# Will this change to a Trainium2 kernel pass its check?

The kernel runs 3 model parts in a row (loftr, wavlm, wan) on the 8 cores of one Trainium2 chip. It is written with Tile and Bass and kept as a source tree under src/, which a build step joins into one file. The check builds it, runs it in the instruction-level simulator with the race detector on, and compares the outputs with a reference. The source before the change passes.

## The change

~~~diff
--- a/src/loftr/attention.py
+++ b/src/loftr/attention.py
@@ -1,5 +1,6 @@
 from src.common.exchange import SWAP_COLUMNS
 from src.common.types import ACT, ALU, BF16, PART
+from src.common.warm import NS
 from src.loftr.config import FLOOR, TILES
 from src.loftr.qkv import GROUPS, Qkv, biases
 HEADS = ((0, slice(0, 64)), (1, slice(64, 128)))
@@ -116,6 +117,7 @@
     q.values(2)
     a.divide(0)
     a.values(1)
+    k.warm.fill(2 * NS)
     a.scores(2)
     a.roots(1)
     a.states(2)
--- a/src/loftr/config.py
+++ b/src/loftr/config.py
@@ -12,6 +12,6 @@
 )
 OWN_VECTORS = (("loftr_b_q", 1, 128, own_heads), ("loftr_b_k", 1, 128, own_heads))
 ROW_BIASES = ("b_o", "b_mdown", "b_mup")
-N_ROWS = 4
+N_ROWS = 128
 SHARDS = {}
 
--- a/src/loftr/load.py
+++ b/src/loftr/load.py
@@ -13,6 +13,7 @@
         k.nc.sync.dma_start(out=tile[:], in_=k.ins["loftr_x"][PART * i : PART * i + PART, :])
 def rows(k, batch):
     k.live["loftr.x"] = x = k.sbuf("loftr.x")
+    k.nc.gpsimd.memset(x[:], 0.0)
     for i in range(TILES):
         batch.add(x, x[CHUNK * i : CHUNK * i + CHUNK, :], k.ins["loftr_x"][own_tokens(k.pids[batch.queue], i), :])
 def small(k, batch):
--- a/src/loftr/mlp.py
+++ b/src/loftr/mlp.py
@@ -5,6 +5,7 @@
 from src.common.pipe import copy
 from src.common.transpose import columns_with_gain, rows_to_columns
 from src.common.types import ACT, ALU, BF16
+from src.common.warm import NS
 from src.loftr.config import EPS, N_ROWS, ROW_BIASES, TILES, TOKENS
 CHUNKS = (slice(0, 384), slice(384, 768))
 def row_index(name):
@@ -15,9 +16,10 @@
     t["loftr.x2_ps"] = banks = [k.psum([TOKENS, 384]) for _ in CHUNKS]
     for ps, at in zip(banks, CHUNKS):
         pick, row = row_bias(k, rows, N_ROWS, row_index("b_o"), at.start, at.stop, TOKENS)
-        started = accumulate(nc, ps[:], [(pick, row), (k.consts.ident[0:TOKENS, 0:TOKENS], x[:, at])], stop=False)
+        started = accumulate(nc, ps[:], [(pick, row), (k.consts.ident[:, 0:TOKENS], x[:, at])], stop=False)
     k.mark("loftr.mix + 1 us", started)
     start_up(k)
+    k.warm.fill(5 * NS)
     raw = k.small("ln80_raw", [TOKENS, 2, nc.vector.BN_STATS_DIM])
     for n, (ps, at) in enumerate(zip(banks, CHUNKS)):
         accumulate(nc, ps[:], [(mix[:, i, :], w[:, i, at]) for i in range(6)], start=False)
--- a/src/loftr/plan.py
+++ b/src/loftr/plan.py
@@ -12,7 +12,7 @@
     Buf("loftr.b_v", (128,), BF16, "start", "loftr.attn"),
     Buf("loftr.causal", (128,), BF16, "start", "loftr.attn"),
     Buf("loftr.x_all", (D,), BF16, "start", "loftr.attn", bufs=TILES),
-    Buf("loftr.x", (D,), BF16, "start", "loftr.out", rows=TOKENS),
+    Buf("loftr.x", (D,), BF16, "start", "loftr.out"),
     Buf("loftr.junk", (D,), BF16, "loftr.qkv", "loftr.qkv"),
     Buf("loftr.hT", (6, TILES * PART), BF16, "loftr.qkv", "loftr.attn"),
     Buf("loftr.e", (256,), F32, "loftr.qkv", "loftr.attn", bufs=4),
--- a/src/schedule.py
+++ b/src/schedule.py
@@ -31,7 +31,7 @@
         batch("tables", "sync", other_tables, wavlm_load.positions), fill(1),
     ),
     "loftr.up": (tables(GELU), mlp.up),
-    "loftr.down": (mlp.down, tables(LOGS), mlp.rows, turn_vectors, wavlm_load.gains, rope.tables),
+    "loftr.down": (mlp.down, tables(LOGS), mlp.rows, turn_vectors, wavlm_load.gains, rope.tables, fill(0.43)),
     "wavlm.qkv": (
         load("wavlm.w_o", "wavlm.w_up", "wavlm.w_down", "wan.w_mod/a", "wan.w_ck"), wavlm_qkv.qkv,
     ),
@@ -47,7 +47,7 @@
     ),
     "wavlm.mlp": (wavlm_mlp.mlp, close, opened("wan.x"), tables(LOGS)),
     "wan.mod": (
-        memory.values, load("wan.w_mod:1/b", "wan.w_v", "wan.w_up|0", "wan.w_up|2"), memory.key_roots, memory.scale_keys,
+        memory.values, load("wan.w_mod:1/b", "wan.w_v", "wan.w_up|0", "wan.w_up|2"), memory.key_roots, memory.scale_keys, fill(0.65),
     ),
     "wan.memory": (),
     "wavlm.reduce": (step(wavlm_mlp.reduce, fold.gain_and_bias),),
@@ -70,16 +70,16 @@
     "wan.rope": (rope.query_scale,),
     "wan.attn": (wan_attention.attend,),
     "wan.gates": (
-        arrived("wan.cv_hbm", "wan.ck_hbm"), load("wan.w_cq|1", "wan.w_cq|3"), memory.fetch, close,
-        load("wan.w_co|0", "wan.w_co|2", "wan.w_co|1", "wan.w_co|3", "wan.w_up|3"),
-        opened("wan.h2"), mod.gate2, step(mod.gain, 4), fill(1),
+        mod.gate2, arrived("wan.cv_hbm", "wan.ck_hbm"), load("wan.w_cq|1", "wan.w_cq|3"), memory.fetch, close,
+        load("wan.w_co|0", "wan.w_co|2", "wan.w_co|1", "wan.w_co|3", "wan.w_up|3", "wan.w_down"),
+        opened("wan.h2"), step(mod.gain, 4), fill(1),
     ),
     "wan.out": (wan_out.out_projection,),
     "wan.queries": (cross.queries,),
     "wan.cross": (cross.cross,),
     "wan.crossout": (wan_out.cross_out,),
     "wan.gather": (
-        wan_out.gather_rows, close, fetched("wan.h2b"), load("wan.w_down"),
+        wan_out.gather_rows, close, fetched("wan.h2b"),
         opened("wan.parts"), mlp.send_output, enter.send_output, tables(GELU),
         mod.gate5, wan_mlp.bias_rows, fill(2.2),
     ),
--- a/src/wan/load.py
+++ b/src/wan/load.py
@@ -7,8 +7,8 @@
     Load("wan.w_mod:1/b", share=(768, 3072), gate="wavlm.parts + 3 us"), Load("wan.w_v", own=256), Load("wan.w_up|0"), Load("wan.w_up|2"),
     Load("wan.w_o|0", gate="wan.xT"), Load("wan.w_o|1", piece=768),
     Load("wan.w_o|2", gate="wan.stat_q_all"), Load("wan.w_o|3"), Load("wan.w_cq|0"), Load("wan.w_cq|2", piece=768), Load("wan.w_up|1"),
-    Load("wan.w_cq|1", gate="wan.mix_all"), Load("wan.w_cq|3"), *(Load(f"wan.w_co|{q}") for q in (0, 2, 1, 3)),
-    Load("wan.w_up|3"), Load("wan.w_down", rows=HTILE),
+    Load("wan.w_cq|1", gate="wan.mix + 1 us"), Load("wan.w_cq|3"), *(Load(f"wan.w_co|{q}") for q in (0, 2, 1, 3)),
+    Load("wan.w_up|3"), Load("wan.w_down", rows=HTILE, piece=384),
 ]
 def small(k, batch):
     nc, ins, t = k.nc, k.ins, k.live
--- a/src/wan/mod.py
+++ b/src/wan/mod.py
@@ -44,7 +44,9 @@
                 for part in (high, low):
                     lhs = part[:, f : f + 1].to_broadcast([128, TOKENS])
                     k.nc.tensor.matmul(ps[p, n, :], lhs, k.consts.ident, start=part is high, stop=part is low)
-        k.nc.vector.tensor_copy(gate[:, 384 * c : 384 * c + 384], ps[:].rearrange("p n c -> p (n c)"))
+        one = k.nc.vector.tensor_copy(gate[:, 384 * c : 384 * c + 384], ps[:].rearrange("p n c -> p (n c)"))
+        if c == 0:
+            k.mark("wan.mix + 1 us", one)
 def gate5(k):
     high, low = _two_parts(k, 5)
     k.live["wan.gate5"] = gate = k.sbuf("wan.gate5")
--- a/src/wan/plan.py
+++ b/src/wan/plan.py
@@ -16,7 +16,7 @@
     *quarters("cq", D, *[("wan.qk", "wan.queries"), ("wan.gates", "wan.queries")] * 2),
     *quarters("co", D, *[("wan.gates", "wan.crossout")] * 4),
     *quarters("up", HIDDEN, *[(first, "wan.up") for first in ("wan.mod", "wan.qk", "wan.mod", "wan.gates")]),
-    Buf("wan.w_down", (HTILES, D), BF16, "wan.gather", "wan.down"),
+    Buf("wan.w_down", (HTILES, D), BF16, "wan.gates", "wan.down"),
 ]
 EARLY = [
     Buf("wan.rows", (D,), BF16, "start", "wan.reduce"),
--- a/src/wavlm/attention.py
+++ b/src/wavlm/attention.py
@@ -28,6 +28,7 @@
         for head in range(2):
             for key in range(2):
                 k.nc.tensor.transpose(turned[:, head, key, :], p[:, head, key * 128 : (key + 1) * 128], k.consts.ident)
+        k.warm.fill(2 * NS if u == 3 else 0)
     def copy(self, u):
         b, i = divmod(u, 2)
         if i == 0:
--- a/src/wavlm/load.py
+++ b/src/wavlm/load.py
@@ -3,6 +3,7 @@
 from src.common.halves import HALVES
 from src.common.linear import row_pick
 from src.common.stream import Load
+from src.common.types import PART
 from src.wavlm.config import HALF, ROW_BIASES, ROW_GAINS, TOKENS
 LOADS = [Load(f"wavlm.w_{name}", own=128) for name in "qkv"] + [Load("wavlm.w_o", gate="loftr.y"), Load("wavlm.w_up"), Load("wavlm.w_down")]
 def small(k, batch):
@@ -13,6 +14,7 @@
         batch.add(rows, rows[i : i + 1, :], ins["wavlm_" + name].rearrange("(o c) -> o c", o=1))
     batch.add(rows, rows[2:3, 0:128], ins["wavlm_b_v"].rearrange("(o c) -> o c", o=1)[:, own_heads(k.pids[batch.queue], 128)])
     t["wavlm.gain_rows"] = gains = k.sbuf("wavlm.gain_rows")
+    nc.gpsimd.memset(gains[:], 0.0)
     for i, name in enumerate(ROW_GAINS):
         batch.add(gains, gains[i : i + 1, :], ins["wavlm_" + name].rearrange("(o c) -> o c", o=1))
     t["wavlm.kp"] = kp = k.sbuf("wavlm.kp")
@@ -23,7 +25,7 @@
         ps = k.psum([128, HALF])
         for h, p in HALVES:
             row = k.live["wavlm.gain_rows"][:, HALF * h : HALF * (h + 1)]
-            k.nc.tensor.matmul(ps[p, :], row_pick(k, len(ROW_GAINS), i, TOKENS), row, start=True, stop=True)
+            k.nc.tensor.matmul(ps[p, :], row_pick(k, PART, i, TOKENS), row, start=True, stop=True)
         k.nc.scalar.copy(gains[:, i, :], ps[:])
 def positions(k, batch):
     k.live["wavlm.pos"] = pos = k.sbuf("wavlm.pos")
--- a/src/wavlm/plan.py
+++ b/src/wavlm/plan.py
@@ -9,7 +9,7 @@
     Buf("wavlm.w_up", (6, HIDDEN), BF16, "wavlm.qkv", "wavlm.mlp"),
     Buf("wavlm.w_down", (3, D), BF16, "wavlm.qkv", "wavlm.mlp"),
     Buf("wavlm.rows", (D,), BF16, "start", "wavlm.reduce"),
-    Buf("wavlm.gain_rows", (D,), BF16, "start", "loftr.down", rows=4),
+    Buf("wavlm.gain_rows", (D,), BF16, "start", "loftr.down"),
     Buf("wavlm.gains", (4, HALF), BF16, "loftr.down", "wavlm.end"),
     Buf("wavlm.pos", (2, 2, 256), BF16, "start", "wavlm.attn"),
     Buf("wavlm.hT", (8, 6 * TOKENS), BF16, "loftr.qkv", "wavlm.qkv"),
~~~

## Review

The first question is which files make up src/, so that the load stream and marks can be found and opened.

~~~text
$ wc -l src/*
     1 src/NAME
   206 src/build.py
    61 src/common/arena.py
    70 src/common/consts.py
    52 src/common/exchange.py
    51 src/common/halves.py
    41 src/common/kernel.py
     9 src/common/linear.py
     7 src/common/norm.py
     8 src/common/order.py
    11 src/common/own.py
    49 src/common/pipe.py
     5 src/common/pipeline.py
    19 src/common/softmax.py
     8 src/common/stages.py
    34 src/common/steps.py
    58 src/common/stream.py
    19 src/common/transpose.py
     9 src/common/types.py
    46 src/common/vectors.py
    12 src/common/warm.py
   127 src/loftr/attention.py
    16 src/loftr/config.py
    30 src/loftr/load.py
    95 src/loftr/mlp.py
    38 src/loftr/plan.py
    88 src/loftr/qkv.py
     8 src/main.py
   103 src/schedule.py
    49 src/wan/attention.py
    25 src/wan/config.py
    73 src/wan/cross.py
    29 src/wan/enter.py
    38 src/wan/fold.py
    32 src/wan/load.py
    58 src/wan/memory.py
   107 src/wan/mlp.py
    57 src/wan/mod.py
    71 src/wan/out.py
   113 src/wan/plan.py
    32 src/wan/qkv.py
    42 src/wan/rope.py
    54 src/wavlm/attention.py
    19 src/wavlm/config.py
    35 src/wavlm/load.py
    64 src/wavlm/mlp.py
    23 src/wavlm/out.py
    37 src/wavlm/plan.py
    28 src/wavlm/qkv.py
  2267 total
~~~

The list shows 49 files, among them src/common/stream.py and kernel.py. The next question is how src/common/stream.py places the loads on queues and what a gate name does.

~~~text
$ cat -n src/common/stream.py | sed -n '1,58p'
1	import re
2	from dataclasses import dataclass
3	from src.common.order import after
4	from src.common.own import own_heads, own_share
5	from src.common.types import PART
6	RING = 8
7	PIECE = 1536
8	@dataclass(frozen=True)
9	class Load:
10	    buf: str
11	    own: int = 0
12	    share: tuple = ()
13	    rows: int = PART
14	    gate: str = ""
15	    piece: int = PIECE
16	class Batch:
17	    def __init__(self, k, queue, name):
18	        self.k, self.queue, self.name, self.items, self.tiles = k, queue, name, [], []
19	    def add(self, tile, out, src):
20	        self.items.append((out, src))
21	        if not any(tile is t for t in self.tiles):
22	            self.tiles.append(tile)
23	    def issue(self, gate=""):
24	        k = self.k
25	        sem = k.tc.alloc_semaphore("batch_" + self.name)
26	        with k.tc.tile_critical(name="batch_" + self.name, done={(sem, 16 * len(self.items)): self.tiles}) as section:
27	            for out, src in self.items:
28	                self.queue.dma_start(out=out, in_=src).then_inc(sem, 16)
29	        if gate:
30	            after(k.tc, section, k.exchange.sent[gate], "the exchange has the DMA engines to itself")
31	class Stream:
32	    def __init__(self, k, loads):
33	        self.k, self.loads, self.count = k, {load.buf: load for load in loads}, 0
34	        self.ring = [k.tc.alloc_semaphore(f"stream{i}") for i in range(RING)]
35	    def issue(self, *names):
36	        for name in names:
37	            self._issue(self.loads.pop(name))
38	    def _issue(self, load):
39	        k = self.k
40	        sem, self.count = self.ring[self.count % RING], self.count + 1
41	        k.live[load.buf] = tile = k.sbuf(load.buf)
42	        name, kind, part = re.fullmatch(r"([^/:|]+)([:|]?)(\d?)(?:/.*)?", load.buf).groups()
43	        src = k.ins[name.replace(".", "_")].rearrange("(k p) n -> p k n", p=load.rows)
44	        if load.share:
45	            src = src[:, :, own_share(k.pid, *load.share)]
46	        if load.own:
47	            src = src[:, :, own_heads(k.pid, load.own)]
48	        if kind:
49	            n = src.shape[1] // {":": 2, "|": 4}[kind]
50	            src = src[:, n * int(part) : n * (int(part) + 1), :]
51	        n = -(-src.shape[2] // load.piece)
52	        width = src.shape[2] // n
53	        with k.tc.tile_critical(name="load_" + re.sub(r"\W", "_", load.buf), done={(sem, 16 * n): [tile]}) as section:
54	            for lo in range(0, n * width, width):
55	                at = slice(lo, lo + width)
56	                k.nc.sync.dma_start(out=tile[0 : load.rows, :, at], in_=src[:, :, at]).then_inc(sem, 16)
57	        if load.gate:
58	            after(k.tc, section, k.exchange.sent[load.gate], "the exchange has the DMA engines to itself")
~~~

Stream line 58 looks a gate up in exchange.sent. The question here is what the mark method in src/common/kernel.py does with a name.

~~~text
$ cat -n src/common/kernel.py | sed -n '1,41p'
1	from src.common.arena import Arena
2	from src.common.consts import Consts
3	from src.common.exchange import Exchange
4	from src.common.pipe import Pipe
5	from src.common.stream import Batch, Stream
6	from src.common.types import F32
7	from src.common.vectors import Vectors
8	from src.common.warm import Warm
9	class Pids(dict):
10	    def __missing__(self, queue):
11	        self[queue] = queue.partition_id()
12	        return self[queue]
13	class Kernel:
14	    def __init__(self, tc, ins, outs, pool, psum, scratch, bufs, loads, exchanges, shared):
15	        self.tc, self.nc, self.ins, self.outs = tc, tc.nc, ins, outs
16	        self.arena = Arena(tc, pool, psum, bufs)
17	        self.scratch = scratch
18	        self.sbuf, self.psum = self.arena.sbuf, self.arena.psum
19	        self.live = self.arena.live
20	        self.pids = Pids()
21	        self.exchange = Exchange(self, exchanges, shared)
22	        self.stream = Stream(self, loads)
23	        self.vectors = Vectors(self)
24	        self.consts = Consts(self)
25	        self.warm = Warm(self)
26	        self._pipe_sets = []
27	    @property
28	    def pid(self):
29	        return self.pids[self.nc.sync]
30	    def small(self, name, shape, dtype=F32):
31	        return self.scratch.tile(shape, dtype, name=name, tag=name)
32	    def mark(self, name, instruction):
33	        self.exchange.sent[name] = instruction
34	        return instruction
35	    def pipe_semaphores(self):
36	        if not self._pipe_sets:
37	            self._pipe_sets = [[self.tc.alloc_semaphore(f"pipe{i}_{e}") for e in ("pe", "dve", "act")] for i in range(Pipe.SETS)]
38	        self._pipe_sets.append(self._pipe_sets.pop(0))
39	        return self._pipe_sets[-1]
40	    def batch(self, queue, name):
41	        return Batch(self, queue, name)
~~~

Kernel lines 32 to 34 show that a mark stores an instruction in exchange.sent. The question here is what src/schedule.py runs around wan.gates and in which order.

~~~text
$ cat -n src/schedule.py | sed -n '1,80p'
1	from concourse import mybir
2	from src.common import consts, halves, vectors, warm
3	from src.common.kernel import Kernel
4	from src.common.stages import STAGES
5	from src.common.steps import arrived, batch, close, fetched, fill, ident, load, make_pairs, opened, other_tables, step, tables, turn_vectors, vectors_of
6	from src.loftr import attention, load as loftr_load, mlp, plan as loftr_plan
7	from src.wan import attention as wan_attention, cross, enter, fold, load as wan_load, memory, mlp as wan_mlp, mod
8	from src.wan import out as wan_out, plan as wan_plan, qkv as wan_qkv, rope
9	from src.wavlm import attention as wavlm_attention, load as wavlm_load, mlp as wavlm_mlp, out as wavlm_out
10	from src.wavlm import plan as wavlm_plan, qkv as wavlm_qkv
11	PLAN = [*consts.BUFS, *halves.BUFS, *warm.BUFS, *vectors.BUFS, *loftr_plan.BUFS, *wavlm_plan.BUFS, *wan_plan.BUFS]
12	LOADS = [*loftr_load.LOADS, *wavlm_load.LOADS, *wan_load.LOADS]
13	EXCHANGES = {**loftr_plan.EXCHANGES, **wavlm_plan.EXCHANGES, **wan_plan.EXCHANGES}
14	SHARED = {**loftr_plan.SHARED, **wavlm_plan.SHARED, **wan_plan.SHARED}
15	ORDERED = {getattr(mybir.EngineType, e) for e in ("SP", "PE", "DVE", "Activation", "Pool")}
16	LOGS, GELU = "natural_log_exp_and_others", "gelu_apprx_tanh_and_others"
17	WORK = {
18	    "start": (
19	        loftr_load.tokens, tables(LOGS), batch("first", "scalar", ident, vectors_of("first"), loftr_load.small),
20	        load("loftr.w_k"), batch("own", "sync", vectors_of("own"), loftr_load.own), load("loftr.w_q", "loftr.w_v", "loftr.w_o"),
21	        batch("rows", "gpsimd", loftr_load.rows), load("loftr.w_mup:0", "loftr.w_mup:1"),
22	        batch("later", "sync", vectors_of("later"), wavlm_load.small, wan_load.small, wan_load.angles),
23	        opened("loftr.mix"), fill(4),
24	    ),
25	    "loftr.qkv": (attention.heads,),
26	    "loftr.attn": (
27	        attention.attend, opened("loftr.y"),
28	    ),
29	    "loftr.out": (
30	        mlp.out_projection, load("loftr.w_mdown:0", "loftr.w_mdown:1", "wavlm.w_q", "wavlm.w_k", "wavlm.w_v"),
31	        batch("tables", "sync", other_tables, wavlm_load.positions), fill(1),
32	    ),
33	    "loftr.up": (tables(GELU), mlp.up),
34	    "loftr.down": (mlp.down, tables(LOGS), mlp.rows, turn_vectors, wavlm_load.gains, rope.tables),
35	    "wavlm.qkv": (
36	        load("wavlm.w_o", "wavlm.w_up", "wavlm.w_down", "wan.w_mod/a", "wan.w_ck"), wavlm_qkv.qkv,
37	    ),
38	    "wavlm.attn": (
39	        wavlm_attention.attend, batch("memory", "sync", wan_load.memory, gate="wavlm.mix_all"), load("wan.w_k"),
40	        opened("wavlm.h2"), wavlm_mlp.fold, fill(0.65),
41	    ),
42	    "wavlm.out": (wavlm_out.out_projection,),
43	    "wavlm.gather": (
44	        wavlm_out.gather_rows, arrived("wavlm.h2T"),
45	        tables(GELU), mod.silu, memory.columns, wavlm_out.residual_rows, load("wan.w_mod:0/b", "wan.w_cv", "wan.w_q"),
46	        memory.keys, step(mod.modulation, "a"), step(mod.send, "a"), memory.key_sums, step(rope.send_stats, "cstat"), make_pairs,
47	    ),
48	    "wavlm.mlp": (wavlm_mlp.mlp, close, opened("wan.x"), tables(LOGS)),
49	    "wan.mod": (
50	        memory.values, load("wan.w_mod:1/b", "wan.w_v", "wan.w_up|0", "wan.w_up|2"), memory.key_roots, memory.scale_keys,
51	    ),
52	    "wan.memory": (),
53	    "wavlm.reduce": (step(wavlm_mlp.reduce, fold.gain_and_bias),),
54	    "wavlm.end": (),
55	    "wan.x": (enter.enter,),
56	    "wan.values": (
57	        step(fold.weights, "k"), step(fold.weights, "q"), load("wan.w_o|0", "wan.w_o|1"), fold.column_biases, step(mod.modulation, "b"),
58	        step(fold.weights, "v"), fold.row_bias,
59	    ),
60	    "wan.qk": (
61	        wan_qkv.rows_copy, step(wan_qkv.project, "k", 0), step(wan_qkv.project, "k", 1), step(wan_qkv.stats, "k"), step(rope.turn, "k", 0),
62	        step(rope.send_stats, "stat_k"), step(memory.send, "cv"), step(memory.send, "ck"), step(mod.send, "b"),
63	        step(wan_qkv.project, "q", 0), step(rope.turn, "k", 1), step(wan_qkv.project, "q", 1), step(wan_qkv.stats, "q"), step(rope.turn, "q", 0),
64	        step(rope.send_stats, "stat_q"), arrived("wan.stat_k_all", "wan.stat_q_all"),
65	        load("wan.w_o|2", "wan.w_o|3", "wan.w_cq|0", "wan.w_cq|2", "wan.w_up|1"), enter.residual,
66	    ),
67	    "wan.v": (
68	        step(rope.turn, "q", 1), rope.key_scale, step(wan_qkv.values, (0, 1, 2)), step(rope.scale_key, 0), step(rope.scale_key, 1),
69	    ),
70	    "wan.rope": (rope.query_scale,),
71	    "wan.attn": (wan_attention.attend,),
72	    "wan.gates": (
73	        arrived("wan.cv_hbm", "wan.ck_hbm"), load("wan.w_cq|1", "wan.w_cq|3"), memory.fetch, close,
74	        load("wan.w_co|0", "wan.w_co|2", "wan.w_co|1", "wan.w_co|3", "wan.w_up|3"),
75	        opened("wan.h2"), mod.gate2, step(mod.gain, 4), fill(1),
76	    ),
77	    "wan.out": (wan_out.out_projection,),
78	    "wan.queries": (cross.queries,),
79	    "wan.cross": (cross.cross,),
80	    "wan.crossout": (wan_out.cross_out,),
~~~

src/schedule.py lines 72 to 76 show gate2 after the load of wan.w_cq|1, whose gate becomes gate2's mark in the change; the change moves gate2 first. The question here is which tiles src/loftr/load.py writes and in which rows.

~~~text
$ cat -n src/loftr/load.py | sed -n '1,30p'
1	from src.common.consts import causal_table
2	from src.common.own import own_heads, own_tokens
3	from src.common.stream import Load
4	from src.common.types import CHUNK, PART
5	from src.loftr.config import D, N_ROWS, ROW_BIASES, TILES
6	LOADS = [
7	    *(Load(f"loftr.w_{name}", own=128) for name in "kqv"), Load("loftr.w_o"), Load("loftr.w_mup:0"), Load("loftr.w_mup:1"),
8	    Load("loftr.w_mdown:0", gate="loftr.mix + 1 us"), Load("loftr.w_mdown:1"),
9	]
10	def tokens(k):
11	    k.live["loftr.x_all"] = [k.sbuf("loftr.x_all") for _ in range(TILES)]
12	    for i, tile in enumerate(k.live["loftr.x_all"]):
13	        k.nc.sync.dma_start(out=tile[:], in_=k.ins["loftr_x"][PART * i : PART * i + PART, :])
14	def rows(k, batch):
15	    k.live["loftr.x"] = x = k.sbuf("loftr.x")
16	    for i in range(TILES):
17	        batch.add(x, x[CHUNK * i : CHUNK * i + CHUNK, :], k.ins["loftr_x"][own_tokens(k.pids[batch.queue], i), :])
18	def small(k, batch):
19	    nc, t = k.nc, k.live
20	    t["loftr.rows"], t["loftr.causal"] = rows, mask = k.sbuf("loftr.rows"), k.sbuf("loftr.causal")
21	    nc.gpsimd.memset(rows[0:N_ROWS, :], 0.0)
22	    for i, name in enumerate(ROW_BIASES):
23	        src = k.ins["loftr_" + name].rearrange("(o c) -> o c", c=D)
24	        batch.add(rows, rows[i : i + src.shape[0], :], src)
25	    batch.add(mask, mask[:], nc.inline_tensor(causal_table(), name="loftr_causal")[:, :])
26	    t["loftr.v"] = v = k.sbuf("loftr.v")
27	    nc.gpsimd.memset(v[:], 1.0)
28	def own(k, batch):
29	    k.live["loftr.b_v"] = row = k.sbuf("loftr.b_v")
30	    batch.add(row, row[0:1, :], k.ins["loftr_b_v"].rearrange("(o c) -> o c", o=1)[:, own_heads(k.pids[batch.queue], 128)])
~~~

Stream lines 57 and 58 order a gated load after exchange.sent of its gate. The question here is what src/common/exchange.py stores in sent.

~~~text
$ cat -n src/common/exchange.py | sed -n '1,52p'
1	from src.common.types import BF16, CORES
2	GROUP = [list(range(CORES))]
3	class Exchange:
4	    def __init__(self, k, buffers, shared):
5	        self.k, self.buffers, self.shared = k, buffers, shared
6	        self.arrived = {}
7	        self.sent = {}
8	        self.open_name = None
9	    def open(self, name, stream=None):
10	        k = self.k
11	        for b in self.buffers[name]:
12	            k.live[b] = self._in_hbm(b) if b in self.shared else k.sbuf(b)
13	        outs = [self._all(b) for b in self.buffers[name]]
14	        self.open_name, self.block = name, k.tc.collective(replica_groups=GROUP, shared_outs=outs, sems=len(outs), stream=stream)
15	        self.cc = self.block.__enter__()
16	        self.incs = {b: (sem, 0) for b, sem in zip(self.buffers[name], self.cc.sems)}
17	    def _in_hbm(self, name):
18	        return self.k.nc.dram_tensor(name.replace(".", "_"), list(self.shared[name]), BF16, addr_space="Shared")
19	    def _all(self, name):
20	        return self.k.live[name][:, :] if name in self.shared else self.k.live[name][:]
21	    def send(self, buf, form, src, dst=None, **more):
22	        name = self.buffers[self.open_name][buf] if isinstance(buf, int) else buf
23	        dst, (sem, inc) = self.k.live[name][:] if dst is None else dst, self.incs[name]
24	        self.incs[name] = sem, inc + self.cc.remote_dma_broadcast_einops(dst, src, remote_sem=sem, **form, **more)
25	        self.sent[self.open_name] = self.sent[name] = self.cc.last_trigger
26	    def wait(self, *names):
27	        for name in names:
28	            wait = self.cc.wait_inc(*self.incs.pop(name), acquire=[self._all(name)])
29	            self.arrived.setdefault(self.open_name, wait)
30	            self.arrived[name] = wait
31	    def close(self):
32	        self.wait(*self.incs)
33	        self.block.__exit__(None, None, None)
34	        self.open_name = None
35	SLOTS = dict(repeat="R p c -> S p R c")
36	ROWS = dict(repeat="R (j t) c -> S (R j) t c")
37	TILE_MAJOR_ROWS = dict(repeat="R (t j) c -> S (R j) t c")
38	SWAP_COLUMNS = dict(rearrange="R p S c -> S p R c")
39	SWAP_ROWS = dict(rearrange="R (S j) c -> S (R j) c")
40	SWAP_TILE_ROWS = dict(rearrange="R (S j) t c -> S (R j) t c")
41	def gather(k, name, src):
42	    k.exchange.send(name + "_hbm", SLOTS, src, k.live[name + "_hbm"][:, :].rearrange("p (r c) -> p r c", r=CORES))
43	def fetch(k, name):
44	    k.live[name] = tile = k.sbuf(name)
45	    k.nc.sync.dma_start(out=tile[:].rearrange("p r c -> p (r c)"), in_=k.live[name + "_hbm"][:, :])
46	def by_token(rows, tiles):
47	    return rows[:, :].rearrange("(t m) c -> m t c", t=tiles)
48	def store(k, queue, out, rows):
49	    n = out.shape[1] // 2
50	    with k.tc.If(k.pids[queue] == 0):
51	        for at in (slice(0, n), slice(n, 2 * n)):
52	            queue.dma_start(out=out[:, at], in_=rows[:, at])
~~~

The change reads x and rows over more partitions, both with a memset before: that of x in the change, that of rows in line 21 of src/loftr/load.py. The hazards are gate2 ahead of arrived and close, the mark, memset order and row extents. Next: what do gate2 and its helpers in src/wan/mod.py read?

~~~text
$ cat -n src/wan/mod.py | sed -n '1,57p'
1	from src.common.exchange import SLOTS
2	from src.common.halves import HALVES
3	from src.common.pipe import copy
4	from src.common.types import ACT, ALU, BF16, F32
5	from src.wan.config import TILES, TOKENS
6	PARTS = {"a": (3, "wan_b_mod"), "b": (6, "wan_b_mod+")}
7	def silu(k):
8	    nc, cond = k.nc, k.vectors["wan_cond"]
9	    half, k.live["wan.silu"] = k.small("wan_half", [128, TILES]), k.sbuf("wan.silu")
10	    nc.scalar.activation(half[:], cond, ACT.Tanh, scale=0.5)
11	    nc.vector.tensor_scalar(half[:], half[:], 1.0, 0.5, op0=ALU.add, op1=ALU.mult)
12	    nc.vector.tensor_tensor(k.live["wan.silu"][:], half[:], cond, ALU.mult)
13	def modulation(k, part):
14	    nc, t, (tiles, bias) = k.nc, k.live, PARTS[part]
15	    w = [t["wan.w_mod/a"]] if part == "a" else [t[f"wan.w_mod:{n}/b"] for n in range(2)]
16	    x, ps, n = t["wan.silu"], k.psum([128, tiles]), TILES // len(w)
17	    for m in range(tiles):
18	        for i in range(TILES):
19	            nc.tensor.matmul(ps[:, m : m + 1], w[i // n][:, i % n, m * 128 : (m + 1) * 128], x[:, i : i + 1], start=i == 0, stop=i == TILES - 1)
20	    t["wan.mod_own/" + part] = own = k.sbuf("wan.mod_own/" + part)
21	    nc.vector.tensor_tensor(own[:], ps[:], k.vectors[bias], ALU.add)
22	def send(k, part):
23	    all_cores = k.live["wan.mod/" + part][:].rearrange("p (r m) -> p r m", r=8)
24	    k.exchange.send("wan.mod/" + part, SLOTS, k.live["wan.mod_own/" + part][:], all_cores)
25	def vector(k, i):
26	    part, at = ("a", i) if i < 2 else ("b", i - 2)
27	    return k.live["wan.mod/" + part][:, TILES * at : TILES * at + TILES]
28	def gain(k, i):
29	    k.live[f"wan.gain{i}"] = gain = k.scratch.tile([128, TILES], F32, name=f"wan_gain{i}", tag=f"wan_gain{i}", bufs=1)
30	    k.nc.vector.tensor_scalar_add(gain[:], vector(k, i), 1.0)
31	def _two_parts(k, i):
32	    high, low = k.small("wan_high", [128, TILES], BF16), k.small("wan_low", [128, TILES], BF16)
33	    k.nc.vector.tensor_copy(high[:], vector(k, i))
34	    k.nc.vector.tensor_tensor(low[:], vector(k, i), high[:], ALU.subtract)
35	    return high, low
36	def gate2(k):
37	    high, low = _two_parts(k, 2)
38	    k.live["wan.gate2"] = gate = k.sbuf("wan.gate2")
39	    for c in range(2):
40	        ps = k.psum([128, 3, 128])
41	        for n in range(3):
42	            for h, p in HALVES:
43	                f = 6 * h + 3 * c + n
44	                for part in (high, low):
45	                    lhs = part[:, f : f + 1].to_broadcast([128, TOKENS])
46	                    k.nc.tensor.matmul(ps[p, n, :], lhs, k.consts.ident, start=part is high, stop=part is low)
47	        k.nc.vector.tensor_copy(gate[:, 384 * c : 384 * c + 384], ps[:].rearrange("p n c -> p (n c)"))
48	def gate5(k):
49	    high, low = _two_parts(k, 5)
50	    k.live["wan.gate5"] = gate = k.sbuf("wan.gate5")
51	    for c in range(4):
52	        ps = k.psum([128, 3, 128])
53	        for n in range(3):
54	            for part in (high, low):
55	                lhs = part[:, 3 * c + n : 3 * c + n + 1].to_broadcast([128, 128])
56	                k.nc.tensor.matmul(ps[:, n, :], lhs, k.consts.ident, start=part is high, stop=part is low)
57	        copy(k.nc.scalar if c % 2 else k.nc.vector, gate[:, 384 * c : 384 * c + 384], ps[:].rearrange("p n c -> p (n c)"))
~~~

Mod.py lines 26 to 37 show gate2 reads wan.mod/b. Exchange lines 26 to 34 show that close waits for each buffer not yet waited for. The question here is which buffers src/wan/plan.py plans in which stages.

~~~text
$ cat -n src/wan/plan.py | sed -n '1,80p'
1	from src.common.arena import Buf
2	from src.common.types import BF16, F32
3	from src.wan.config import D, HALF, HEADS, HIDDEN, HTILES, MEMORY, TILES, TOKENS
4	def quarters(name, width, *first_and_last):
5	    return [Buf(f"wan.w_{name}|{q}", (3, width), BF16, first, last) for q, (first, last) in enumerate(first_and_last)]
6	WEIGHTS = [
7	    Buf("wan.w_mod:0/b", (6, 768), BF16, "wavlm.gather", "wan.values"),
8	    Buf("wan.w_mod:1/b", (6, 768), BF16, "wan.mod", "wan.values"),
9	    Buf("wan.w_mod/a", (TILES, 384), BF16, "wavlm.qkv", "wavlm.gather"),
10	    Buf("wan.w_ck", (TILES, 256), BF16, "wavlm.qkv", "wavlm.gather"),
11	    Buf("wan.w_cv", (TILES, 256), BF16, "wavlm.gather", "wan.mod"),
12	    Buf("wan.w_k", (TILES, 256), BF16, "wavlm.attn", "wan.values"),
13	    Buf("wan.w_q", (TILES, 256), BF16, "wavlm.gather", "wan.values"),
14	    Buf("wan.w_v", (TILES, 256), BF16, "wan.mod", "wan.v"),
15	    *quarters("o", D, *[("wan.values", "wan.out")] * 2, *[("wan.qk", "wan.out")] * 2),
16	    *quarters("cq", D, *[("wan.qk", "wan.queries"), ("wan.gates", "wan.queries")] * 2),
17	    *quarters("co", D, *[("wan.gates", "wan.crossout")] * 4),
18	    *quarters("up", HIDDEN, *[(first, "wan.up") for first in ("wan.mod", "wan.qk", "wan.mod", "wan.gates")]),
19	    Buf("wan.w_down", (HTILES, D), BF16, "wan.gather", "wan.down"),
20	]
21	EARLY = [
22	    Buf("wan.rows", (D,), BF16, "start", "wan.reduce"),
23	    Buf("wan.cos_in", (4, 64), BF16, "start", "loftr.down"),
24	    Buf("wan.sin_in", (4, 64), BF16, "start", "loftr.down"),
25	    Buf("wan.twice", (4, 64, 2), BF16, "loftr.down", "loftr.down", bufs=2),
26	    Buf("wan.cosT", (512,), BF16, "loftr.down", "wan.rope"),
27	    Buf("wan.sinT", (512,), BF16, "loftr.down", "wan.rope"),
28	    Buf("wan.mem", (2, D), BF16, "wavlm.attn", "wavlm.gather"),
29	    Buf("wan.memT", (TILES, MEMORY), BF16, "wavlm.gather", "wan.mod"),
30	    Buf("wan.silu", (TILES,), BF16, "wavlm.attn", "wan.attn"),
31	    Buf("wan.mod_own/b", (6,), F32, "wan.values", "wan.queries"),
32	    Buf("wan.mod/b", (48,), F32, "wavlm.mlp", "wan.reduce"),
33	    Buf("wan.mod_own/a", (3,), F32, "wavlm.attn", "wan.mod"),
34	    Buf("wan.mod/a", (24,), F32, "wavlm.attn", "wan.reduce"),
35	    Buf("wan.gate2", (HALF,), F32, "wan.gates", "wan.out"),
36	    Buf("wan.gate5", (D,), F32, "wan.gather", "wan.down"),
37	    Buf("wan.ck", (2, MEMORY), BF16, "wavlm.gather", "wan.crossout"),
38	    Buf("wan.cv", (2, 256), BF16, "wavlm.gather", "wan.crossout"),
39	    Buf("wan.csq", (2, MEMORY), BF16, "wavlm.gather", "wan.values"),
40	    Buf("wan.cstat", (MEMORY,), F32, "wavlm.gather", "wavlm.end"),
41	    Buf("wan.cstat_all", (MEMORY,), F32, "wavlm.attn", "wan.mod"),
42	    Buf("wan.crk", (MEMORY,), F32, "wan.mod", "wan.mod"),
43	    Buf("wan.ck_all", (HEADS, MEMORY), BF16, "wan.gates", "wan.cross"),
44	    Buf("wan.cv_all", (HEADS // 2, 2, 256), BF16, "wan.gates", "wan.cross"),
45	]
46	SELF = [
47	    Buf("wan.w_qf", (6, 256), BF16, "wavlm.mlp", "wan.qk"),
48	    Buf("wan.w_kf", (6, 256), BF16, "wavlm.mlp", "wan.qk"),
49	    Buf("wan.w_vf", (6, 256), BF16, "wavlm.mlp", "wan.attn"),
50	    *(Buf("wan.fold_" + name, (6, 256), F32, "wavlm.reduce", "wan.values") for name in "kqv"),
51	    Buf("wan.fold_b", (8,), F32, "wan.x", "wan.qk"),
52	    Buf("wan.fold_row", (256,), BF16, "wan.mod", "wan.attn"),
53	    Buf("wan.b_v", (256,), BF16, "start", "wan.values"),
54	    Buf("wan.xn", (384,), BF16, "wan.x", "wan.x"),
55	    Buf("wan.x", (3, 128), BF16, "wan.x", "wan.v"),
56	    Buf("wan.xT", (8, 6 * TOKENS), BF16, "wavlm.mlp", "wan.v"),
57	    Buf("wan.xTv", (6, 512), BF16, "wan.qk", "wan.attn"),
58	    Buf("wan.sq", (2, 512), BF16, "wan.qk", "wan.qk", bufs=2),
59	    Buf("wan.qg", (2, 512), BF16, "wan.qk", "wan.v"),
60	    Buf("wan.kg", (2, 512), BF16, "wan.qk", "wan.v"),
61	    Buf("wan.v", (4, 256), BF16, "wan.v", "wan.attn"),
62	    Buf("wan.stat_q", (512,), F32, "wan.qk", "wan.attn"),
63	    Buf("wan.stat_k", (512,), F32, "wan.qk", "wan.attn"),
64	    Buf("wan.stat_q_all", (512,), F32, "wavlm.mlp", "wan.rope"),
65	    Buf("wan.stat_k_all", (512,), F32, "wavlm.mlp", "wan.rope"),
66	    Buf("wan.rk", (512,), F32, "wan.v", "wan.v"),
67	    Buf("wan.rq", (4,), F32, "wan.rope", "wan.attn"),
68	    Buf("wan.t1", (512,), BF16, "wan.qk", "wan.v", bufs=2),
69	    Buf("wan.t2", (512,), BF16, "wan.qk", "wan.v", bufs=2),
70	    Buf("wan.qT", (2, 512), BF16, "wan.qk", "wan.attn"),
71	    Buf("wan.kT", (2, 512), BF16, "wan.qk", "wan.attn"),
72	    Buf("wan.p", (1, 512), BF16, "wan.attn", "wan.attn", bufs=3),
73	    Buf("wan.pT", (4, 512), BF16, "wan.attn", "wan.attn", bufs=2),
74	    Buf("wan.mix", (8, 2, TOKENS), BF16, "wan.attn", "wan.queries"),
75	    Buf("wan.mix_all", (16, TOKENS), BF16, "wavlm.mlp", "wan.out"),
76	]
77	CROSS = [
78	    Buf("wan.res", (HALF,), BF16, "wan.qk", "wan.queries"),
79	    Buf("wan.x2", (HALF,), F32, "wan.out", "wan.crossout"),
80	    Buf("wan.x2b", (HALF,), BF16, "wan.out", "wan.queries"),
~~~

wan.mod/b is in exchange wan.x, whose close follows gate2 after the change. The question is whether another wait takes wan.mod/b before the stage wan.gates, and so which waits src/ has in all.

~~~text
$ grep -rnE 'exchange\.(wait|close|arrived)|exchange\b.*for|arrived\(|[( ]close[,)]' src
src/wan/mlp.py:77:        k.exchange.wait(f"wan.parts_{tile}")
src/wan/mlp.py:98:    k.exchange.wait("wan.y_01")
src/wan/mlp.py:101:    k.exchange.close()
src/wan/enter.py:19:    k.exchange.wait("wan.xT")
src/wavlm/attention.py:54:    k.exchange.close()
src/schedule.py:5:from src.common.steps import arrived, batch, close, fetched, fill, ident, load, make_pairs, opened, other_tables, step, tables, turn_vectors, vectors_of
src/schedule.py:44:        wavlm_out.gather_rows, arrived("wavlm.h2T"),
src/schedule.py:48:    "wavlm.mlp": (wavlm_mlp.mlp, close, opened("wan.x"), tables(LOGS)),
src/schedule.py:64:        step(rope.send_stats, "stat_q"), arrived("wan.stat_k_all", "wan.stat_q_all"),
src/schedule.py:73:        arrived("wan.cv_hbm", "wan.ck_hbm"), load("wan.w_cq|1", "wan.w_cq|3"), memory.fetch, close,
src/schedule.py:82:        wan_out.gather_rows, close, fetched("wan.h2b"), load("wan.w_down"),
src/schedule.py:87:    "wan.down": (arrived("loftr.y_all"), arrived("wavlm.y_all"), mlp.output, wavlm_mlp.output, wan_mlp.down),
src/common/steps.py:20:    k.exchange.close()
src/common/steps.py:21:def arrived(*names):
src/common/steps.py:22:    return lambda k: k.exchange.wait(*names)
src/common/steps.py:24:    return lambda k: [exchange.fetch(k, name) for name in names]
src/loftr/mlp.py:82:    k.exchange.wait("wavlm.hT")
src/loftr/attention.py:127:    k.exchange.close()
~~~

None of the waits listed names wan.mod/b; thus wan.mod/b is left to the close after gate2. The question is where the library itself has wait_inc.

~~~text
$ grep -rnE 'shared_out|before its wait|never waited|not acquired|wait_inc\(' lib/concourse/tile.py
(library or docs, not printed)
~~~

The library grep pointed to wait_inc at line 727 of lib/concourse/tile.py. The question is what that wait does for readers of the acquired output and what is promised about readers before it.

~~~text
$ cat -n lib/concourse/tile.py | sed -n '727,806p'
(library or docs, not printed)
~~~

Tile.py lines 737 to 745 say that, for buffers in acquire which the peers wrote, whatever this core reads from or writes to them later is held until the arrivals; they promise nothing for earlier reads. The question now is whether the run reports gate2's read of wan.mod/b.

## Verdict

1. The change moves mod.gate2 ahead of arrived and close in wan.gates, widens row operands, plans wan.w_down earlier and adds warm matmuls.
2. gate2 reads wan.mod/b (mod.py 26, 27, 33, 34, 37). Peers write it in exchange wan.x (mod.py 24). The waits before gate2 take wan.xT (enter.py 19) and both statistics (schedule.py 64); arrived takes cv_hbm and ck_hbm. wan.mod/b is left to close (exchange.py 32).
3. Before, gate2 followed close. wait_inc holds later reads of the buffers in acquire (tile.py 739 to 741); gate2's copy and subtract are now traced earlier. mod.gain 4 stays behind close.
4. The gate's mark is set in gate2, ahead of the load that looks it up (stream.py 58); gate2 reads nothing from that load.
5. loftr.x, loftr.rows and gain_rows get a memset ahead of their DMAs; wider rows then meet zeros. That Tile orders memset and batch was not read: open, likely fine.
6. wan.w_down is loaded in pieces of 384; the load order in the ring is unchanged. Placement, reuse waits and ring counts were not worked through: open.
7. The weightiest is step 3. The data likely arrived in time, but only timing, or queue order that was not read, would order it: a data race is likely.

Forecast: data race.

## The check

~~~text
tile_stack_loftr_wavlm_wan.py: 47 modules, 2119 lines
E   concourse.bass_interp.WorkerRaceCondition: Worker process crashed during simulation: 1 (exit code 1), 2 (exit code 1), 3 (exit code 1), 4 (exit code 1), 5 (exit code 1), 6 (exit code 1), 7 (exit code 1), 8 (exit code 1)
E   Worker 1 raised bass_rust.RaceCondition: Multi-core race on wan_mod_b_1498: prior op issued by core 0, current op issued by core 0 (detected on core 0)
E   READ(wan_mod_b_1498) without proper synchronization with prior op WRITE(wan_mod_b_1498) that updates collective_3_88 to 18, but this READ only waited on collective_3_88 >= 16.
E   Prior Instruction I-1866 :  PL RemoteDMABroadcastHostgenTriggerAnt wait:S[DMAHOSTGEN0_88]>=64 out=[dt.float32@wan_mod_b_1498_set:[[48, 128], [1, 48]]] in=[dt.float32@wan_mod_own_b_1803_set:[[6, 128], [1, 6]]] contiguous_bytes=24 remote_sem=124 remote_sem_name=collective_3_88 local_sem_update=SyncUpdate(sync_type='semaphore', id=139, ant_name='DMAHOSTGEN0_88', update_mode='sem-add-imm', update_value=16, update_reg=None) src_stride_d=0 src_stride_i=262144 src_stride_j=0 dst_stride_s=24 dst_stride_i=262144 dst_stride_j=0 dim_i=128 dim_j=1 dst_shared=False cce=0 cce_dtype=0 replica_group_size=8 port_peer_only=False  layer=timed_kernel/wan.qk
E   Current Instruction I-2156 : DVE TensorCopy wait:S[DMAHOSTGEN0_88]>=80 out=[dt.bfloat16@wan_high_2154_set:[[12, 128], [1, 12]]] in=[dt.float32@wan_mod_b_1498_set:[[48, 128], [1, 12]]]  update:S[DVE_88]++1 layer=timed_kernel/wan.gates
E   Prior WRITE AP: PhysicalAccessPattern(ap=[[48, 128], [1, 6]], offset=0, dtype=dt.float32, dynamic_ap_info=None, memref='wan_mod_b_1498', memsetref='wan_mod_b_1498_set', shape_register=None, bass_ap=None)
E   Current READ AP: PhysicalAccessPattern(ap=[[48, 128], [1, 12]], offset=0, dtype=dt.float32, dynamic_ap_info=None, memref='wan_mod_b_1498', memsetref='wan_mod_b_1498_set', shape_register=None, bass_ap=None)
E   Shadow view of prior WRITE:1354
E   Shadow view of current READ:1454
E   Prior Instruction Traceback:
E     File "test_sim_stack_loftr_wavlm_wan.py", line 1161, in test_tile_stack_loftr_wavlm_wan
E       _rtest()
E     File "test_sim_stack_loftr_wavlm_wan.py", line 867, in test_tile_stack_loftr_wavlm_wan
E       _ret = tile_stack_loftr_wavlm_wan_kernel(tc, ins, outs)
E     File "src/main.py:8, in tile_stack_loftr_wavlm_wan_kernel
E       schedule__run(tc, ins, outs)
E     File "src/schedule.py:103, in schedule__run
E       work(k)
E     File "src/common/steps.py:18, in <lambda>
E       return lambda k: work(k, *args)
E     File "src/wan/mod.py:24, in wan_mod__send
E       k.exchange.send("wan.mod/" + part, common_exchange__SLOTS, k.live["wan.mod_own/" + part][:], all_cores)
E     File "src/common/exchange.py:24, in send
E       self.incs[name] = sem, inc + self.cc.remote_dma_broadcast_einops(dst, src, remote_sem=sem, **form, **more)
E     File "concourse/tile.py", line 989, in remote_dma_broadcast_einops
E     File "concourse/bass.py", line 830, in remote_dma_broadcast_einops
E   Current Instruction Traceback:
E     File "test_sim_stack_loftr_wavlm_wan.py", line 1161, in test_tile_stack_loftr_wavlm_wan
E       _rtest()
E     File "test_sim_stack_loftr_wavlm_wan.py", line 867, in test_tile_stack_loftr_wavlm_wan
E       _ret = tile_stack_loftr_wavlm_wan_kernel(tc, ins, outs)
E     File "src/main.py:8, in tile_stack_loftr_wavlm_wan_kernel
E       schedule__run(tc, ins, outs)
E     File "src/schedule.py:103, in schedule__run
E       work(k)
E     File "src/wan/mod.py:37, in wan_mod__gate2
E       high, low = wan_mod___two_parts(k, 2)
E     File "src/wan/mod.py:33, in wan_mod___two_parts
E       k.nc.vector.tensor_copy(high[:], wan_mod__vector(k, i))
E   caused by RuntimeError: in instruction I-2156: OpDebugInfo(OpDebugInfoData { op_name: None, tensorizer_id: None, filename: Some("tile_stack_loftr_wavlm_wan.py"), lineno: Some(1187), bass_funcname: Some("wan_mod___two_parts"), kernel_name: Some("test_tile_stack_loftr_wavlm_wan:timed_kernel/wan.gates"), 
E   (The other workers' errors are in this exception's `raised`, and on stderr.)
1 failed
~~~

## Finding the cause

The run reported a RaceCondition on wan_mod_b_1498, read by gate2 in wan.gates, which answers the question on wan.mod/b. The next question is whether the wait on wan.mod/b traced before gate2, with gate2 left in its new place, lets the check pass.

The message names wan_mod_b_1498: the DVE TensorCopy I-2156 from src/wan/mod.py line 33, reached by gate2 at line 37, reads it, and the wait printed on that instruction is on DMAHOSTGEN0_88. The prior write is the broadcast I-1866 sent in mod.py line 24, which brings collective_3_88 to 18, while the read is covered to 16. The peers' writes are announced by Exchange.wait in src/common/exchange.py lines 26 to 28, whose acquire holds later reads. For wan.mod/b that call came from close alone, since the earlier waits name wan.xT, the two statistics, cv_hbm and ck_hbm. The change to the wan.gates entry of src/schedule.py put mod.gate2 before arrived and close, so its read was traced before that announcement.

~~~diff
--- a/src/schedule.py
+++ b/src/schedule.py
@@ -70,7 +70,7 @@
     "wan.rope": (rope.query_scale,),
     "wan.attn": (wan_attention.attend,),
     "wan.gates": (
-        mod.gate2, arrived("wan.cv_hbm", "wan.ck_hbm"), load("wan.w_cq|1", "wan.w_cq|3"), memory.fetch, close,
+        arrived("wan.mod/b"), mod.gate2, arrived("wan.cv_hbm", "wan.ck_hbm"), load("wan.w_cq|1", "wan.w_cq|3"), memory.fetch, close,
         load("wan.w_co|0", "wan.w_co|2", "wan.w_co|1", "wan.w_co|3", "wan.w_up|3", "wan.w_down"),
         opened("wan.h2"), step(mod.gain, 4), fill(1),
     ),
~~~

The race on wan_mod_b should be gone, since gate2's reads then follow the wait that acquires wan.mod/b, and the close skips the popped entry. The build should accept the order and the check will likely pass. The remaining doubt is the memset order and the placement, which were not worked through.

~~~text
tile_stack_loftr_wavlm_wan.py: 47 modules, 2119 lines
Relative error of output 0 in the simulator: 3.004e-03
Relative error of output 1 in the simulator: 8.234e-03
Relative error of output 2 in the simulator: 7.903e-03
1 passed
~~~

## Why

In src/schedule.py the change put mod.gate2 first in wan.gates, ahead of close, which until then had made the wait for wan.mod/b. The DVE copy at src/wan/mod.py line 33 was thus traced before any wait naming that tile. The first run raised RaceCondition: the broadcast sent at mod.py line 24 updates collective_3_88 to 18, and the read had waited only for 16. With arrived("wan.mod/b") added before mod.gate2, and the rest of the change left in place, the check passed. The two runs differ in that entry alone, so they isolate the missing wait.

In this kernel, gate2 raced when its read of wan.mod/b was traced before the wait naming that tile, and the check passed when it was traced after, whether close or arrived made the wait.

Read before the verdict: src/common/stream.py:1-58, src/common/kernel.py:1-41, src/schedule.py:1-80, src/loftr/load.py:1-30, src/common/exchange.py:1-52, src/wan/mod.py:1-57, src/wan/plan.py:1-80, lib/concourse/tile.py:727-806.
